# Will this change to a Trainium2 kernel pass its check?

The kernel runs 3 model parts in a row (eva02, sana, gemma270) on the 8 cores of one Trainium2 chip. It is written with Tile and Bass and kept as a source tree under src/, which a build step joins into one file. The check builds it, runs it in the instruction-level simulator with the race detector on, and compares the outputs with a reference. The source before the change passes.

## The change

~~~diff
--- a/src/common/consts.py
+++ b/src/common/consts.py
@@ -18,6 +18,7 @@
     for name, n, dtype in (("ones", 128, BF16), ("ones32", 128, FP32), ("zero", 8, FP32), ("minus_half", 16, FP32), ("spare", 8, FP32)):
         c[name] = shelf.put(name, [128, n], dtype)
     c["hot"] = shelf.put("hot", [128, 4, 128], BF16)
+    c["spare_row"] = c["hot"].rearrange("p a b -> p (a b)")
 def load(m, lane):
     table = m.nc.inline_tensor(np.concatenate([np.eye(128, dtype=np.float32), swap_matrix()], axis=1), name="eye_swap")
     m.preload("Exp")
@@ -78,8 +79,7 @@
             whole = source.shape[0] // 128
             batch.add(lane, self.raw[at : at + whole, :], source[0 : whole * 128].rearrange("(n p) -> n p", p=128))
             if whole < n:
-                rest = source[whole * 128 :]
-                batch.add(lane, self.raw[at + whole : at + n, 0 : rest.shape[0]], rest.unsqueeze(0))
+                batch.add(lane, self.raw[at + whole : at + n, :], source[-128 + source.shape[0] :].unsqueeze(0))
         self.loaded = batch.all
     def turn(self, bank):
         m = self.m
--- a/src/common/norm.py
+++ b/src/common/norm.py
@@ -1,7 +1,6 @@
 from concourse import mybir
 from src.common.arena import FP32
 OP = mybir.AluOpType
-ACT = mybir.ActivationFunctionType
 def rsqrt(m, out, var, eps, after):
     m.dve.wait(after)
     m.pool.wait(m.dve.mark(m.nc.vector.tensor_scalar(out, var, eps, None, OP.add)), m.const["ones_at"])
@@ -13,23 +12,16 @@
         self.stats = shelf.put(f"{name}_stats", [128, pieces, 6], FP32)
         self.mv = shelf.put(f"{name}_mv", [128, 2], FP32)
         self.rstd = shelf.put(f"{name}_rstd", [128, 1], FP32)
-        self.nmr = shelf.put(f"{name}_nmr", [128, 1], FP32)
     def piece(self, i, view, *after):
         self.m.dve.wait(*after)
         self.last = self.m.dve.mark(self.m.nc.vector.bn_stats(self.stats[:, i, :], view))
         return self.last
-    def close(self, eps, for_act=True):
+    def close(self, eps):
         m, v = self.m, self.m.nc.vector
         m.dve.wait(self.last)
-        flat = self.stats.rearrange("p a b -> p (a b)")
-        self.ready = rsqrt(m, self.rstd, self.mv[:, 1:2], eps, m.dve.mark(v.bn_aggr(self.mv, flat)))
-        m.dve.wait(self.ready)
-        if for_act:
-            self.ready_act = m.dve.mark(v.tensor_scalar(self.nmr, self.mv[:, 0:1], self.rstd, -1.0, OP.mult, OP.mult))
-    def rows_dve(self, out, in_):
+        self.joined = m.dve.mark(v.bn_aggr(self.mv, self.stats.rearrange("p a b -> p (a b)")))
+        self.ready = rsqrt(m, self.rstd, self.mv[:, 1:2], eps, self.joined)
+    def rows(self, out, in_):
         self.m.dve.wait(self.ready)
         return self.m.dve.mark(self.m.nc.vector.tensor_scalar(out, in_, self.mv[:, 0:1], self.rstd, OP.subtract, OP.mult))
-    def rows_act(self, out, in_):
-        self.m.act.wait(self.ready_act)
-        return self.m.act.mark(self.m.nc.scalar.activation(out, in_, ACT.Identity, bias=self.nmr, scale=self.rstd))
 
--- a/src/common/stream.py
+++ b/src/common/stream.py
@@ -32,6 +32,11 @@
         load = self.by_name[name]
         self.m.pe.wait(load.ready)
         return self.view(load, part)
+    def use_all(self, name, n):
+        load = self.by_name[name]
+        self.m.pe.wait(load.ready)
+        tiles = sum(shape[1] for _, shape, _ in load.parts)
+        return self.slots[load.slot][:, 0 : tiles * n].rearrange("p (k n) -> p k n", n=n)
     def done(self, name, mark):
         self.by_name[name].freed = mark
     def hold(self, name, *marks):
--- a/src/common/turn.py
+++ b/src/common/turn.py
@@ -12,8 +12,8 @@
 def out_scaled(m, lane, bank, pieces, after):
     lane.wait(after)
     marks = []
-    for at, dst, scale, bias in pieces:
-        src = m.psum.half_words(bank)[0 : dst.shape[0], at : at + dst.shape[1]]
+    for at, dst, scale, bias, *rows in pieces:
+        src = m.psum.half_words(bank)[rows[0] if rows else slice(0, 128), at : at + dst.shape[1]]
         if lane is m.act:
             inst = m.nc.scalar.activation(dst, src, ACT.Identity, bias=bias, scale=scale)
         else:
@@ -27,17 +27,14 @@
     mark = lane.mark(inst)
     m.bank_free(mark, bank)
     return mark
-def own_tokens(m, z, z_marks, out, tiles, banks, scale, bias):
-    marks = [None] * tiles
-    for base in range(0, tiles, 8):
-        for half, lane in ((0, m.act), (1, m.dve)):
-            mine = [k for k in range(base + half, min(base + 8, tiles), 2)]
-            if not mine:
-                continue
-            bank = banks[(base // 8 * 2 + half) % len(banks)]
-            done = blocks(m, bank, [z[:, k * 128 : (k + 1) * 128] for k in mine], [z_marks(k) for k in mine])
-            pieces = [(i * 128, out[:, k, :], scale(k), bias(k)) for i, k in enumerate(mine)]
-            for k, mark in zip(mine, out_scaled(m, lane, bank, pieces, done)):
-                marks[k] = mark
-    return marks
+def normalized(m, moments, x, z, out, pieces, scale, bias, again=()):
+    marks = {}
+    for ks, bank, lane in pieces:
+        cols = slice(ks[0] * 128, ks[-1] * 128 + 128)
+        done = moments.rows(z[:, cols], x[:, cols])
+        turned = blocks(m, bank, [z[:, k * 128 : (k + 1) * 128] for k in ks], [done])
+        places = [(i, k) for i, k in enumerate(ks)] + [(ks.index(b), k) for b, k in again if b in ks]
+        got = out_scaled(m, lane, bank, [(i * 128, out[:, k, :], scale(k), bias(k)) for i, k in places], turned)
+        marks |= {k: mark for (_, k), mark in zip(places, got)}
+    return [marks[k] for k in sorted(marks)]
 
--- /dev/null
+++ b/src/common/warm.py
@@ -0,0 +1,7 @@
+def keep(m, bank, count, *after):
+    m.pe.wait(*after)
+    m.bank_wait(bank)
+    for _ in range(count):
+        inst = m.nc.tensor.matmul(m.psum.bank(bank), m.const["eye"], m.const["spare_row"], start=True, stop=True)
+    m.bank_free(m.pe.mark(inst), bank)
+
--- a/src/eva02/attend.py
+++ b/src/eva02/attend.py
@@ -60,17 +60,17 @@
         peaks.find(m, L, 0, tile, 2 * (tile % 3))
         if tile == 4:
             peaks.to_row(m, L, 0, 0, 6)
-    peaks.find(m, L, 1, 0, 4)
+    peaks.find(m, L, 1, 0, 4, False)
     peaks.to_row(m, L, 0, 1, 7)
     after_rows()
     scores(m, L, 0)
     scores(m, L, 1)
-    peaks.find(m, L, 1, 1, 6)
+    peaks.find(m, L, 1, 1, 6, False)
     for step in range(16):
         values(m, L, step)
         if step < 6:
             scores(m, L, step + 2)
-            peaks.find(m, L, 1, step + 2, 6)
+            peaks.find(m, L, 1, step + 2, 6, False)
         elif step == 6:
             peaks.to_row(m, L, 1, 0, 6)
             peaks.to_row(m, L, 1, 1, 7)
--- a/src/eva02/config.py
+++ b/src/eva02/config.py
@@ -6,6 +6,6 @@
 CHUNK = 448
 HID_CHUNKS = HID // CHUNK
 HID_KT = -(-HID // 128)
-LAST = HID - 128 * (HID_KT - 1)
+OLD = 128 * HID_KT - HID
 SCORE_SCALE = 0.125
 
--- a/src/eva02/ffn.py
+++ b/src/eva02/ffn.py
@@ -33,21 +33,17 @@
     m.dve.wait(last)
     L.half_at = getattr(L, "half_at", []) + [m.dve.mark(m.nc.vector.bn_aggr(L.half[:, g, :], L.stats[g].rearrange("p a b -> p (a b)")))]
     L.peer_half_at = getattr(L, "peer_half_at", []) + [m.exchange.to_peer(f"half{g}", L.half_peer[1 - g], L.half[:, g, :], [L.half_at[g]])]
-def down(m, L, rows, g, base, between=lambda i: None):
-    marks = [None, None]
-    for i in range(4):
-        last = i == 3
-        ks = (9, 10) if last else range(3 * i, 3 * i + 3)
-        parts = [m.stream.use(f"e_down{i}", p) for p in range(2 if last else 1)]
-        rhs = (lambda k, cols: parts[k - 9][:, cols]) if last else (lambda k, cols: parts[0][:, k - 3 * i, cols])
-        lhs = lambda k: L.zhT[0 : (C.LAST if k == 10 else 128), g, k, :]
-        for half in range(2):
-            cols = slice(half * 512, half * 512 + 512)
-            bias = rows.row("eva02_b_down", half * 512, half * 512 + 512) if last and g == 0 else None
-            marks[half] = dense.group(m, base + half, 512, lhs, lambda k: rhs(k, cols), ks, bias, lambda k: L.zhT_at[g][k], i == 0, last)
-        if g == 0:
-            m.stream.done(f"e_down{i}", marks[1])
-        between(i)
+def down(m, L, rows, g, base, between=lambda half: None):
+    marks = []
+    views = [m.stream.use_all(f"e_down{i}", C.D) for i in range(4)]
+    for half in range(2):
+        cols = slice(half * 512, half * 512 + 512)
+        bias = rows.row("eva02_b_down", half * 512, half * 512 + 512) if g == 0 else None
+        rhs = lambda k: views[k // 3][:, k % 3, cols]
+        marks.append(dense.group(m, base + half, 512, lambda k: L.zhT[:, g, k, :], rhs, range(C.HID_KT), bias, lambda k: L.zhT_at[g][k]))
+        between(half)
+    for i in range(4 if g == 0 else 0):
+        m.stream.done(f"e_down{i}", marks[1])
     return marks
 def send_part(m, L, marks, base):
     sent = []
--- a/src/eva02/hidden.py
+++ b/src/eva02/hidden.py
@@ -24,14 +24,14 @@
         L.zh_at[g].append(m.dve.mark(inst))
 def turned(m, L, g, cols, banks, lanes):
     L.zhT_at[g] = [None] * C.HID_KT
+    spans = [(k * 128, k * 128 + 128) for k in range(C.HID_KT - 1)] + [(C.HID - 128, C.HID)]
     for i, (bank, lane) in enumerate(zip(banks, lanes)):
         ks = range(4 * i, min(4 * i + 4, C.HID_KT))
-        blocks = [L.zh[:, g, k * 128 : min((k + 1) * 128, C.HID)] for k in ks]
-        done = turn.blocks(m, bank, blocks, [L.zh_at[g][min((ks[-1] * 128 + 127) // C.CHUNK, C.HID_CHUNKS - 1)]])
+        done = turn.blocks(m, bank, [L.zh[:, g, a:b] for a, b in spans[ks[0] : ks[-1] + 1]], [L.zh_at[g][(spans[ks[-1]][1] - 1) // C.CHUNK]])
         pieces = []
         for j, k in enumerate(ks):
-            n = blocks[j].shape[1]
-            pieces.append((j * 128, L.zhT[0:n, g, k, :], cols.col("eva02_g_hid", k)[0:n, :], cols.col("eva02_b_hid", k)[0:n, :]))
+            rows = slice(C.OLD if k == C.HID_KT - 1 else 0, 128)
+            pieces.append((j * 128, L.zhT[rows, g, k, :], cols.col("eva02_g_hid", k)[rows, :], cols.col("eva02_b_hid", k)[rows, :], rows))
         for k, mark in zip(ks, turn.out_scaled(m, lane, bank, pieces, done)):
             L.zhT_at[g][k] = mark
 
--- a/src/eva02/layer.py
+++ b/src/eva02/layer.py
@@ -1,3 +1,5 @@
+from src.common import warm
+from src.eva02 import config as C
 from src.eva02 import attend, ffn, hidden, norm_in, project, qkv, rope, tokens
 def fill(m, L):
     g, pool = m.nc.gpsimd, m.pool
@@ -8,6 +10,9 @@
             pool.wait(pool.mark(g.memset(L.arm[n][other, h, :], value)))
     L.arm_filled = pool.so_far
     L.va_ones = pool.mark(g.memset(L.va, 1.0))
+def clear_old(m, L):
+    for g in range(2):
+        m.dve.mark(m.nc.vector.memset(L.zhT[0 : C.OLD, g, C.HID_KT - 1, :], 0.0))
 def begin(m, L):
     L.rstd_at, L.z_at, L.turned, L.hT_at = {}, {}, {}, {0: [], 1: []}
     L.raw_at, L.products_at, L.turn_free, L.turns, L.arm_at, L.row_at, L.peak_at, L.mix_at = {}, {}, [None, None], 0, {}, {}, {}, {}
@@ -44,15 +49,17 @@
     rope.combine(m, L, "q", 1)
     qkv.keep_v(m, L, 1)
 def rest(m, L, cols, rows, with_half):
+    clear_old(m, L)
     marks = project.project(m, L, rows)
     project.residual(m, L, marks)
     project.turn_own(m, L, cols)
     ffn.gate_up(m, L, rows)
     L.zh_at, L.zhT_at = {}, {}
     hidden.normalize(m, L, 1)
+    warm.keep(m, 3, 8, L.half_at[1])
     hidden.turned(m, L, 1, cols, (4, 5, 6), (m.act, m.dve, m.act))
     hidden.normalize(m, L, 0)
-    own_turned = lambda i: i == 1 and hidden.turned(m, L, 0, cols, (7, 4, 5), (m.act, m.dve, m.act))
+    own_turned = lambda half: half == 0 and hidden.turned(m, L, 0, cols, (7, 4, 5), (m.act, m.dve, m.act))
     marks = ffn.down(m, L, rows, 1, 0, own_turned)
     ffn.send_part(m, L, marks, 0)
     m.stream.hold("s_o0", L.part_at)
--- a/src/eva02/peaks.py
+++ b/src/eva02/peaks.py
@@ -1,22 +1,26 @@
 from concourse import mybir
 OP = mybir.AluOpType
 ROW = (64, 0)
-def find(m, L, h, tile, pair):
-    q, k = L.arm["q"], L.arm["k"]
+def find(m, L, h, tile, pair, whole=True):
+    q, k, v = L.arm["q"], L.arm["k"], m.nc.vector
+    done = []
     for half in range(2):
         m.pe.wait(L.arm_at["q", tile // 4], L.arm_at["k", half])
         m.bank_wait(pair + half)
         rhs = k[:, h, half * 512 : half * 512 + 512]
-        inst = m.nc.tensor.matmul(m.psum.bank(pair + half), q[:, h, tile * 128 : (tile + 1) * 128], rhs, start=True, stop=True)
-    m.dve.wait(m.pe.mark(inst))
-    both = m.psum.banks(pair, 2).rearrange("p a b -> p (a b)")
-    mark = L.peak_at[h, tile] = m.dve.mark(m.nc.vector.tensor_reduce(L.peak[:, h, tile : tile + 1], both, mybir.AxisListType.X, OP.max))
-    m.bank_free(mark, pair, pair + 1)
+        done.append(m.pe.mark(m.nc.tensor.matmul(m.psum.bank(pair + half), q[:, h, tile * 128 : (tile + 1) * 128], rhs, start=True, stop=True)))
+    for half in range(1 if whole else 2):
+        m.dve.wait(done[1] if whole else done[half])
+        src = m.psum.banks(pair, 2).rearrange("p a b -> p (a b)") if whole else m.psum.bank(pair + half)
+        mark = m.dve.mark(v.tensor_reduce(L.peak[:, h, tile, half : half + 1], src, mybir.AxisListType.X, OP.max))
+        m.bank_free(mark, *((pair, pair + 1) if whole else (pair + half,)))
+    L.peak_at[h, tile] = mark
 def to_row(m, L, h, half, bank):
     tiles = range(half * 4, half * 4 + 4)
     four = slice(half * 4, half * 4 + 4)
-    m.pool.wait(L.peak_at[h, tiles[-1]])
-    m.pe.wait(m.pool.mark(m.nc.gpsimd.tensor_copy(L.peak16[:, h, four], L.peak[:, h, four])))
+    m.dve.wait(L.peak_at[h, tiles[-1]])
+    first, second = L.peak[:, h, four, 0], L.peak[:, h, four, h]
+    m.pe.wait(m.dve.mark(m.nc.vector.tensor_tensor(L.peak16[:, h, four], first, second, OP.max)))
     m.bank_wait(bank)
     row = slice(ROW[h], ROW[h] + 1)
     for i, t in enumerate(tiles):
--- a/src/eva02/plan.py
+++ b/src/eva02/plan.py
@@ -15,7 +15,7 @@
         self.arm = {"q": w.put("qa", [128, 2, C.TOKENS], BF16), "k": w.put("ka", [128, 2, C.TOKENS], BF16)}
         self.va = w.put("va", [128, 8, 2, 66], BF16)
         self.p = w.put("p", [128, 3, C.TOKENS], BF16)
-        self.peak = w.put("peak", [128, 2, 8], FP32)
+        self.peak = w.put("peak", [128, 2, 8, 2], FP32)
         self.peak16 = w.put("peak16", [128, 2, 8], BF16)
         self.over = w.put("over", [128, 2, 8], FP32)
         self.mix = w.put("mix", [128, 8, 128], BF16)
@@ -55,7 +55,7 @@
             out.append(Load(f"e_{n}{c}", [(0, [128, C.KT, C.CHUNK], ktiles(w[n], c * C.CHUNK, (c + 1) * C.CHUNK))]))
     for i in range(3):
         out.append(Load(f"e_down{i}", [(0, [128, 3, C.D], ktiles(w["down"][i * 384 : (i + 1) * 384, :], 0, C.D))]))
-    tail = [(0, [128, C.D], w["down"][1152:1280, :]), (C.D, [C.LAST, C.D], w["down"][1280:1344, :])]
+    tail = [(0, [128, 1, C.D], ktiles(w["down"][1152:1280, :], 0, C.D)), (C.D, [128, 1, C.D], ktiles(w["down"][C.HID - 128 :, :], 0, C.D))]
     out.append(Load("e_down3", tail))
     return out
 
--- a/src/eva02/project.py
+++ b/src/eva02/project.py
@@ -1,21 +1,18 @@
 from concourse import mybir
-from src.common import dense, turn
+from src.common import dense, turn, warm
 from src.common.norm import Moments
 from src.eva02 import config as C
 OP = mybir.AluOpType
 def trade(m, L):
     L.recv_at = m.exchange.spread("mix", L.recv, L.mixT, L.mixT_at, rearrange="R p (S t) -> S p R t")
 def project(m, L, rows):
-    marks = [None, None]
+    marks = []
+    views = [m.stream.use(f"e_o{i}") for i in range(3)]
+    for half in range(2):
+        cols = slice(half * 512, half * 512 + 512)
+        bias = rows.row("eva02_b_o", half * 512, half * 512 + 512)
+        marks.append(dense.group(m, half, 512, lambda k: L.recv[:, k, :], lambda k: views[k // 3][:, k % 3, cols], range(8), bias, lambda k: L.recv_at))
     for i in range(3):
-        w = m.stream.use(f"e_o{i}")
-        ks = range(i * 3, min(i * 3 + 3, 8))
-        for half in range(2):
-            cols = slice(half * 512, half * 512 + 512)
-            bias = rows.row("eva02_b_o", half * 512, half * 512 + 512) if i == 2 else None
-            marks[half] = dense.group(
-                m, half, 512, lambda k: L.recv[:, k, :], lambda k: w[:, k - i * 3, cols], ks, bias, lambda k: L.recv_at, i == 0, i == 2
-            )
         m.stream.done(f"e_o{i}", marks[1])
     return marks
 def residual(m, L, marks):
@@ -27,14 +24,14 @@
         done = m.dve.mark(m.nc.vector.tensor_tensor(L.x1[:, cols], m.psum.bank(half), L.own[:, cols], OP.add))
         m.bank_free(done, half)
         L.mo.piece(half, L.x1[:, cols], done)
+        warm.keep(m, 7, 4, marks[half], done)
     L.mo.close(C.EPS)
-    L.z_own = [L.mo.rows_dve(L.z[:, 0:512], L.x1[:, 0:512]), L.mo.rows_act(L.z[:, 512:1024], L.x1[:, 512:1024])]
+    warm.keep(m, 7, 4, L.mo.joined)
 def turn_own(m, L, cols):
     m.act.wait(cols.ready)
     m.dve.wait(cols.ready)
-    own = turn.own_tokens(
-        m, L.z, lambda k: L.z_own[k // 4], L.zT[0], C.KT, (2, 3), lambda k: cols.col("eva02_g_m", k), lambda k: cols.col("eva02_b_m", k)
-    )
-    peer = m.exchange.to_peer("zT", L.zT[1], L.zT[0], own[-2:])
+    pieces = [((0, 1, 2, 3), 2, m.act), ((4, 5, 6, 7), 3, m.dve)]
+    own = turn.normalized(m, L.mo, L.x1, L.z, L.zT[0], pieces, lambda k: cols.col("eva02_g_m", k), lambda k: cols.col("eva02_b_m", k))
+    peer = m.exchange.to_peer("zT", L.zT[1], L.zT[0], [own[3], own[7]])
     L.zT_at = [own, [peer] * C.KT]
 
--- a/src/gemma270/layer.py
+++ b/src/gemma270/layer.py
@@ -1,9 +1,8 @@
 from src.gemma270 import attend, ffn, project, qkv
-def attention(m, L, y1_at, meanwhile):
+def attention(m, L, y1_at):
     qkv.tokens(m, L, y1_at)
     qkv.project(m, L)
     qkv.heads(m, L)
-    meanwhile()
     attend.scores(m, L)
     attend.softmax(m, L)
     attend.values(m, L)
--- a/src/sana/config.py
+++ b/src/sana/config.py
@@ -5,7 +5,7 @@
 CHUNKS = D // CHUNK
 UP = [(a, min(a + CHUNK, HID)) for a in range(0, HID, CHUNK)]
 HID_KT = -(-HID // 128)
-LAST = HID - 128 * (HID_KT - 1)
+OLD = 128 * HID_KT - HID
 WITH_SUM = HEAD + 1
 GROUPS = HEADS // 4
 STATE = GROUPS * WITH_SUM
--- a/src/sana/ffn.py
+++ b/src/sana/ffn.py
@@ -3,38 +3,40 @@
 from src.sana import config as C
 OP = mybir.AluOpType
 ACT = mybir.ActivationFunctionType
+def clear_old(m, L):
+    for g in range(2):
+        m.dve.mark(m.nc.vector.memset(L.hidT[0 : C.OLD, g, C.HID_KT - 1, :], 0.0))
 def up(m, L, cols):
     L.hidT_at = [[None] * C.HID_KT for _ in range(2)]
     for g, tokens in enumerate((L.hT, L.hT_peer)):
         for c, (a, b) in enumerate(C.UP):
             w = m.stream.use(f"s_up{c}")
             bank = (4 * g + c) % 4
-            tiles = [slice(x, min(x + 128, b - a)) for x in range(0, b - a, 128)]
+            tiles = [slice(x, x + 128) for x in range(0, b - a - 127, 128)]
+            if tiles[-1].stop < b - a:
+                tiles.append(slice(b - a - 128, b - a))
             ready = lambda k: L.h2T_at[k] if g == 0 else L.peer_at
             done = dense.turned(m, bank, lambda k, t: w[:, k, t], lambda k: tokens[:, k, :], tiles, range(C.KT), ready)
             if g == 1:
                 m.stream.done(f"s_up{c}", done)
             m.act.wait(done, cols.ready)
-            for i, t in enumerate(tiles):
-                k, n = a // 128 + i, t.stop - t.start
-                src = m.psum.bank(bank)[0:n, i * 128 : (i + 1) * 128]
-                bias = cols.col("sana_b_mup", k)[0:n, :]
-                L.hidT_at[g][k] = m.act.mark(m.nc.scalar.activation(L.hidT[0:n, g, k, :], src, ACT.Gelu_apprx_tanh, bias=bias, scale=1.0))
+            for i in range(len(tiles)):
+                k = a // 128 + i
+                rows = slice(C.OLD if k == C.HID_KT - 1 else 0, 128)
+                src = m.psum.bank(bank)[rows, i * 128 : (i + 1) * 128]
+                bias = cols.col("sana_b_mup", k)[rows, :]
+                L.hidT_at[g][k] = m.act.mark(m.nc.scalar.activation(L.hidT[rows, g, k, :], src, ACT.Gelu_apprx_tanh, bias=bias, scale=1.0))
             m.bank_free(L.hidT_at[g][k], bank)
 def down(m, L, rows, g, base):
-    marks = [None] * 3
-    for i in range(4):
-        last = i == 3
-        parts = [m.stream.use(f"s_down{i}", p) for p in range(2 if last else 1)]
-        ks = (9, 10, 11) if last else range(3 * i, 3 * i + 3)
-        lhs = lambda k: L.hidT[0 : (C.LAST if k == 11 else 128), g, k, :]
-        for c in range(3):
-            cols = slice(c * C.CHUNK, (c + 1) * C.CHUNK)
-            bias = rows.row("sana_b_mdown", c * C.CHUNK, (c + 1) * C.CHUNK) if last and g == 0 else None
-            rhs = lambda k: parts[1][:, cols] if k == 11 else parts[0][:, k - 3 * i, cols]
-            marks[c] = dense.group(m, base + c, C.CHUNK, lhs, rhs, ks, bias, lambda k: L.hidT_at[g][k], i == 0, last)
-        if g == 0:
-            m.stream.done(f"s_down{i}", marks[2])
+    views = [m.stream.use_all(f"s_down{i}", C.D) for i in range(4)]
+    marks = []
+    for c in range(3):
+        cols = slice(c * C.CHUNK, (c + 1) * C.CHUNK)
+        bias = rows.row("sana_b_mdown", c * C.CHUNK, (c + 1) * C.CHUNK) if g == 0 else None
+        rhs = lambda k: views[k // 3][:, k % 3, cols]
+        marks.append(dense.group(m, base + c, C.CHUNK, lambda k: L.hidT[:, g, k, :], rhs, range(C.HID_KT), bias, lambda k: L.hidT_at[g][k]))
+    for i in range(4 if g == 0 else 0):
+        m.stream.done(f"s_down{i}", marks[2])
     return marks
 def send_part(m, L, marks, base):
     sent = []
--- a/src/sana/layer.py
+++ b/src/sana/layer.py
@@ -1,7 +1,9 @@
+from src.common import warm
 from src.sana import config as C, ffn, mix, norm_in, project, qkv
-def run(m, L, cols, rows, after_norm, meanwhile):
+def run(m, L, cols, rows, meanwhile):
     L.m1.close(C.EPS)
-    after_norm()
+    warm.keep(m, 7, 4)
+    warm.keep(m, 7, 4, L.m1.joined)
     norm_in.turned(m, L, cols)
     m.dve.mark(m.nc.vector.memset(L.part, 0.0))
     qkv.keys(m, L, rows)
@@ -11,6 +13,7 @@
     qkv.queries(m, L, cols)
     mix.total(m, L, got)
     meanwhile()
+    ffn.clear_old(m, L)
     mix.shares(m, L)
     project.project(m, L, rows)
     project.turned(m, L, cols)
--- a/src/sana/norm_in.py
+++ b/src/sana/norm_in.py
@@ -7,18 +7,10 @@
         L.m1.piece(2, L.y0[:, 0:128], after)
     L.m1.piece(half, L.y0[:, half * 512 : half * 512 + 512], after)
 def turned(m, L, cols):
-    z_at = [L.m1.rows_dve(L.z[:, 0:512], L.y0[:, 0:512]), L.m1.rows_act(L.z[:, 512:1024], L.y0[:, 512:1024])]
-    L.hT_at = [None] * C.KT
-    g = lambda k: cols.col("sana_g_a", k)
-    b = lambda k: cols.col("sana_b_a", k)
-    for half, lane in ((0, m.act), (1, m.dve)):
-        mine = list(range(half, 8, 2))
-        lane.wait(cols.ready)
-        done = turn.blocks(m, 4 + half, [L.z[:, k * 128 : (k + 1) * 128] for k in mine], z_at)
-        pieces = [(i * 128, L.hT[:, k, :], g(k), b(k)) for i, k in enumerate(mine)]
-        if half == 0:
-            mine.append(8)
-            pieces.append((0, L.hT[:, 8, :], g(8), b(8)))
-        for k, mark in zip(mine, turn.out_scaled(m, lane, 4 + half, pieces, done)):
-            L.hT_at[k] = mark
+    m.act.wait(cols.ready)
+    m.dve.wait(cols.ready)
+    pieces = [((0, 1, 2, 3), 4, m.act), ((4, 5, 6, 7), 5, m.dve)]
+    L.hT_at = turn.normalized(
+        m, L.m1, L.y0, L.z, L.hT, pieces, lambda k: cols.col("sana_g_a", k), lambda k: cols.col("sana_b_a", k), [(0, 8)]
+    )
 
--- a/src/sana/plan.py
+++ b/src/sana/plan.py
@@ -43,7 +43,7 @@
         out.append(Load(f"s_up{c}", [(0, [128, C.KT, b - a], ktiles(w["mup"], a, b))]))
     for i in range(3):
         out.append(Load(f"s_down{i}", [(0, [128, 3, C.D], ktiles(w["mdown"][i * 384 : (i + 1) * 384, :], 0, C.D))]))
-    tail = [(0, [128, 2, C.D], ktiles(w["mdown"][1152:1408, :], 0, C.D)), (2 * C.D, [C.LAST, C.D], w["mdown"][1408:1440, :])]
+    tail = [(0, [128, 2, C.D], ktiles(w["mdown"][1152:1408, :], 0, C.D)), (2 * C.D, [128, 1, C.D], ktiles(w["mdown"][C.HID - 128 :, :], 0, C.D))]
     out.append(Load("s_down3", tail))
     return out
 
--- a/src/sana/project.py
+++ b/src/sana/project.py
@@ -1,5 +1,5 @@
 from concourse import mybir
-from src.common import dense, turn
+from src.common import dense, turn, warm
 from src.common.norm import Moments
 from src.sana import config as C
 OP = mybir.AluOpType
@@ -17,13 +17,13 @@
                 mark = m.dve.mark(m.nc.vector.tensor_tensor(L.x1[:, lo:hi], m.psum.bank(c)[:, lo - a : hi - a], y, OP.add))
         m.bank_free(mark, c)
         L.m2.piece(c, L.x1[:, a:b], mark)
+    warm.keep(m, 7, 4, mark)
     L.m2.close(C.EPS)
+    warm.keep(m, 7, 4, L.m2.joined)
 def turned(m, L, cols):
-    z = [L.m2.rows_dve(L.z[:, 0:640], L.x1[:, 0:640]), L.m2.rows_act(L.z[:, 640:1152], L.x1[:, 640:1152])]
     m.act.wait(cols.ready)
     m.dve.wait(cols.ready)
-    own = L.h2T_at = turn.own_tokens(
-        m, L.z, lambda k: z[k // 5], L.hT, C.KT, (4, 5, 6, 7), lambda k: cols.col("sana_g_m", k), lambda k: cols.col("sana_b_m", k)
-    )
-    L.peer_at = m.exchange.to_peer("s_hT", L.hT_peer, L.hT, own[-2:])
+    pieces = [((0, 1, 2), 4, m.act), ((3, 4, 5), 5, m.dve), ((6, 7, 8), 6, m.act)]
+    L.h2T_at = turn.normalized(m, L.m2, L.x1, L.z, L.hT, pieces, lambda k: cols.col("sana_g_m", k), lambda k: cols.col("sana_b_m", k))
+    L.peer_at = m.exchange.to_peer("s_hT", L.hT_peer, L.hT, [L.h2T_at[5], L.h2T_at[8]])
 
--- a/src/schedule.py
+++ b/src/schedule.py
@@ -62,20 +62,21 @@
         eva02.rest(m, E, cols, rows, lambda half, mark: norm_in.moments(m, S, half, mark))
         load_cache(m, G, "v", [E.recv_at])
         m.stream.issue(upto="s_up0")
+        there = [m.exchange.to_first("y0", y0_all, E.y, E.y_at)]
     with m.section("sana"):
         m.preload("Gelu_apprx_tanh")
-        there = []
         def while_state_travels():
             gemma_tables.build(m, G, gcols)
             for i in range(len(cache.GROUPS)):
                 cache.turn_keys(m, G, i, 3 + i % 4, (m.act, m.dve)[i % 2])
-        sana.run(m, S, scols, rows, lambda: there.append(m.exchange.to_first("y0", y0_all, E.y, E.y_at)), while_state_travels)
+        sana.run(m, S, scols, rows, while_state_travels)
         m.stream.issue()
         m.exchange.await_at_first(there[0], y0_all)
     store(nc, outs[0], y0_all, E.y)
     with m.section("gemma270_attention"):
         m.preload("Exp")
-        gemma.attention(m, G, S.y_at, lambda: there.append(m.exchange.to_first("y1", y1_all, S.y, [S.y_at])))
+        there.append(m.exchange.to_first("y1", y1_all, S.y, [S.y_at]))
+        gemma.attention(m, G, S.y_at)
         m.exchange.await_at_first(there[1], y1_all)
     store(nc, outs[1], y1_all, S.y)
     with m.section("gemma270_rest"):
~~~

## Review

The diff adds sana ffn.clear_old, a DVE memset of the first C.OLD rows of L.hidT's last k-tile, with no wait in front of it, right after meanwhile() in src/sana/layer.py. A matching memset on L.zhT sits in src/eva02/layer.py. Where are hidT and zhT placed, and which lines read or write them?

~~~text
$ grep -rnE 'hidT|zhT\b|hidT_at|clear_old' src
src/sana/plan.py:26:        self.hidT = w3.put("hidT", [128, 2, C.HID_KT, 128], BF16)
src/sana/ffn.py:7:    L.hidT_at = [[None] * C.HID_KT for _ in range(2)]
src/sana/ffn.py:22:                L.hidT_at[g][k] = m.act.mark(m.nc.scalar.activation(L.hidT[0:n, g, k, :], src, ACT.Gelu_apprx_tanh, bias=bias, scale=1.0))
src/sana/ffn.py:23:            m.bank_free(L.hidT_at[g][k], bank)
src/sana/ffn.py:30:        lhs = lambda k: L.hidT[0 : (C.LAST if k == 11 else 128), g, k, :]
src/sana/ffn.py:35:            marks[c] = dense.group(m, base + c, C.CHUNK, lhs, rhs, ks, bias, lambda k: L.hidT_at[g][k], i == 0, last)
src/eva02/plan.py:37:        self.zhT = f.put("zhT", [128, 2, C.HID_KT, 128], BF16)
src/eva02/ffn.py:43:        lhs = lambda k: L.zhT[0 : (C.LAST if k == 10 else 128), g, k, :]
src/eva02/hidden.py:34:            pieces.append((j * 128, L.zhT[0:n, g, k, :], cols.col("eva02_g_hid", k)[0:n, :], cols.col("eva02_b_hid", k)[0:n, :]))
~~~

The grep put hidT at src/sana/plan.py:26 on a shelf called w3 and zhT at src/eva02/plan.py:37 on a shelf f; the readers and writers listed are in the two ffn.py files and hidden.py. Which tiles share bytes with hidT on the shelves around line 26 of src/sana/plan.py, and where does w3 begin?

~~~text
$ cat -n src/sana/plan.py | sed -n '1,50p'
1	from src.common.arena import BF16, FP32, Shelf, region_start
2	from src.common.stream import Load
3	from src.sana import config as C
4	Y0_AT = 27904
5	class Plan:
6	    def __init__(self, m, y0):
7	        self.y0 = y0
8	        assert y0.tensor.manual_sbuf_range[0] == region_start("work") + Y0_AT
9	        w = Shelf(m.sbuf, "s", "work")
10	        self.z = w.put("z", [128, C.D], BF16)
11	        self.hT = w.put("hT", [128, C.KT, 128], BF16)
12	        self.x1 = w.put("x1", [128, C.D], FP32)
13	        self.mix = w.put("mix", [128, C.D], BF16)
14	        self.mixT = w.put("mixT", [128, C.KT, 128], BF16)
15	        self.part = w.put("part", [128, 8 * C.SHARE], FP32)
16	        self.total = w.put("total", [128, C.SHARE], BF16)
17	        self.den = w.put("den", [128, 4, C.GROUPS], FP32)
18	        self.shelf = w
19	        mark = w.at + 1024
20	        w2 = Shelf(m.sbuf, "s", "work", mark)
21	        self.k = w2.put("k", [128, C.D], BF16)
22	        self.v = w2.put("v", [128, C.HEADS, C.WITH_SUM], BF16)
23	        self.qT = w2.put("qT", [128, C.KT, 128], BF16)
24	        assert w2.at <= Y0_AT, w2.at
25	        w3 = Shelf(m.sbuf, "s", "work", mark)
26	        self.hidT = w3.put("hidT", [128, 2, C.HID_KT, 128], BF16)
27	        self.y = w3.put("y", [128, C.D], BF16)
28	        self.sent = w3.put("sent", [128, C.D], BF16)
29	        assert w3.at <= Y0_AT, w3.at
30	        self.hT_peer = m.exchange.box("s_hT_peer", [128, C.KT, 128], BF16)
31	        self.part_peer = m.exchange.box("s_part_peer", [128, C.D], BF16)
32	        self.shares = m.exchange.box("s_shares", [128, 8, C.SHARE], FP32)
33	        self.state = m.exchange.box("s_state", [128, 8 * C.SHARE], BF16)
34	def ktiles(w, a, b):
35	    return w[:, a:b].rearrange("(k p) n -> p k n", p=128)
36	def loads(ins):
37	    w = {k: ins["sana_w_" + k] for k in ("q", "k", "v", "o", "mup", "mdown")}
38	    out = []
39	    for n in "kvqo":
40	        for c in range(C.CHUNKS):
41	            out.append(Load(f"s_{n}{c}", [(0, [128, C.KT, C.CHUNK], ktiles(w[n], c * C.CHUNK, (c + 1) * C.CHUNK))]))
42	    for c, (a, b) in enumerate(C.UP):
43	        out.append(Load(f"s_up{c}", [(0, [128, C.KT, b - a], ktiles(w["mup"], a, b))]))
44	    for i in range(3):
45	        out.append(Load(f"s_down{i}", [(0, [128, 3, C.D], ktiles(w["mdown"][i * 384 : (i + 1) * 384, :], 0, C.D))]))
46	    tail = [(0, [128, 2, C.D], ktiles(w["mdown"][1152:1408, :], 0, C.D)), (2 * C.D, [C.LAST, C.D], w["mdown"][1408:1440, :])]
47	    out.append(Load("s_down3", tail))
48	    return out
~~~

Lines 20 to 28 put k, v and qT on shelf w2 and hidT, y and sent on w3, both starting at the same mark, so hidT overlays k, v and qT. The memset of clear_old comes in the diff before mix.shares. Which lines in src/sana/mix.py, imported by the layer hunk, read v or qT, and in which function?

~~~text
$ cat -n src/sana/mix.py | sed -n '1,70p'
1	from concourse import mybir
2	from src.common import turn
3	from src.sana import config as C
4	OP = mybir.AluOpType
5	def trade(m, L):
6	    return m.exchange.spread("shares", L.shares, L.part, [L.part_at], rearrange="R p (S c) -> S p R c")
7	def total(m, L, got):
8	    m.dve.wait(got)
9	    with m.nc.allow_low_precision("the sum is fp32, the result is a matmul operand"):
10	        inst = m.nc.vector.tensor_reduce(L.total, L.shares.rearrange("p r c -> p c r"), mybir.AxisListType.X, OP.add)
11	    L.state_at = m.exchange.spread("state", L.state, L.total, [m.dve.mark(inst)], repeat="R p c -> S p (R c)")
12	    m.stream.hold("s_down0", L.state_at)
13	def shares(m, L):
14	    v, t = m.nc.vector, m.nc.tensor
15	    m.pe.wait(L.state_at, L.qT_at)
16	    inst = [None] * 4
17	    for j in range(4):
18	        m.bank_wait(j)
19	    for g in range(C.GROUPS):
20	        for j in range(4):
21	            rows, at = slice(32 * j, 32 * j + 32), slice(g * C.WITH_SUM, (g + 1) * C.WITH_SUM)
22	            inst[j] = t.matmul(m.psum.bank(j)[:, at], L.qT[rows, g, :], L.state[rows, at], start=True, stop=True)
23	    done = [m.pe.mark(i) for i in inst]
24	    sums = [m.psum.bank(j, C.STATE).rearrange("p (g e) -> p g e", e=C.WITH_SUM) for j in range(4)]
25	    for j in range(4):
26	        m.dve.wait(done[j])
27	        mark = m.dve.mark(v.tensor_scalar(L.den[:, j, :], sums[j][:, :, C.HEAD], C.MIX_EPS, None, OP.add))
28	    m.dve.wait(mark)
29	    m.dve.wait(m.dve.mark(v.reciprocal(L.den, L.den)))
30	    out = L.mix.rearrange("p (g j e) -> p g j e", j=4, e=C.HEAD)
31	    for j in range(4):
32	        over = L.den[:, j, :].unsqueeze(2).to_broadcast([128, C.GROUPS, C.HEAD])
33	        mark = m.dve.mark(v.tensor_tensor(out[:, :, j, :], sums[j][:, :, 0 : C.HEAD], over, OP.mult))
34	        m.bank_free(mark, j)
35	    L.mixT_at = []
36	    for bank, lane, ks in ((4, m.act, range(0, 5)), (5, m.dve, range(5, 9))):
37	        done = turn.blocks(m, bank, [L.mix[:, k * 128 : (k + 1) * 128] for k in ks], [mark])
38	        src = m.psum.half_words(bank, len(ks) * 128).rearrange("p (k t) -> p k t", t=128)
39	        L.mixT_at.append(turn.out_plain(m, lane, L.mixT[:, ks[0] : ks[-1] + 1, :], src, bank, done))
~~~

The shelf overlay of k, v, qT by hidT at src/sana/plan.py lines 20 to 28 stands as the leading risk; its byte sizes depend on constants the plan lines name only as C.D, C.KT, C.HID_KT, C.HEADS and C.WITH_SUM. What values do D, KT, HEADS, WITH_SUM and HID have in src/sana/config.py, which the diff edits?

~~~text
$ cat -n src/sana/config.py | sed -n '1,20p'
1	D, HID, HEADS, HEAD = 1152, 2880 // 2, 36, 32
2	EPS, MIX_EPS = 1e-5, 1e-6
3	KT = D // 128
4	CHUNK = 384
5	CHUNKS = D // CHUNK
6	UP = [(a, min(a + CHUNK, HID)) for a in range(0, HID, CHUNK)]
7	HID_KT = -(-HID // 128)
8	LAST = HID - 128 * (HID_KT - 1)
9	WITH_SUM = HEAD + 1
10	GROUPS = HEADS // 4
11	STATE = GROUPS * WITH_SUM
12	SHARE = -(-STATE // 8)
13	Y_WIDTH = 1024
~~~

mix.py line 22 has PE read all groups of L.qT, after waits on state_at and qT_at at line 15, so the earlier memset may hit live qT bytes; config gives D 1152, 36 heads, HID 1440, hence OLD = 12*128-1440 = 96. Does Shelf.put, imported from src/common/arena.py, align or register overlays in a way that shifts or orders these bytes?

~~~text
$ cat -n src/common/arena.py | sed -n '1,60p'
1	from concourse import mybir
2	FP32, BF16 = mybir.dt.float32, mybir.dt.bfloat16
3	WIDTH = {FP32: 4, BF16: 2}
4	BASE, END = 16512, 228320
5	SLOT_BYTES, SLOTS = 7168, 15
6	REGIONS = {
7	    "const": 10624,
8	    "ring": SLOT_BYTES * SLOTS,
9	    "early": 34816,
10	    "mail": 15616,
11	}
12	REGIONS["work"] = END - BASE - sum(REGIONS.values())
13	def region_start(name):
14	    at = BASE
15	    for key, size in REGIONS.items():
16	        if key == name:
17	            return at
18	        at += size
19	    raise KeyError(name)
20	class Sbuf:
21	    def __init__(self, nc):
22	        self.nc = nc
23	        self.placed = {}
24	        nc.alloc_sbuf_tensor("slab", [128, END - BASE], mybir.dt.uint8)
25	        assert nc.sbuf_base == END, nc.sbuf_base
26	    def place(self, name, shape, dtype, region, offset):
27	        n = WIDTH[dtype]
28	        for d in shape[1:]:
29	            n *= d
30	        assert offset % 32 == 0 and offset + n <= REGIONS[region], f"{name}: {offset}+{n} > {REGIONS[region]}"
31	        at = region_start(region) + offset
32	        self.placed[name] = self.nc.alloc_sbuf_tensor_at(name, list(shape), dtype, offset=at)[:]
33	        return self.placed[name]
34	    def touched(self, instructions):
35	        aps = [getattr(a, "bass_ap", None) for i in instructions for a in (*i.ins, *i.outs)]
36	        names = {a.tensor.name for a in aps if a is not None}
37	        return [t for t in self.placed.values() if t.tensor.name in names]
38	class Shelf:
39	    def __init__(self, sbuf, prefix, region, offset=0):
40	        self.sbuf, self.prefix, self.region, self.at = sbuf, prefix, region, offset
41	    def put(self, name, shape, dtype):
42	        n = WIDTH[dtype]
43	        for d in shape[1:]:
44	            n *= d
45	        t = self.sbuf.place(f"{self.prefix}_{name}", shape, dtype, self.region, self.at)
46	        self.at += -(-n // 32) * 32
47	        return t
48	class Psum:
49	    def __init__(self, nc):
50	        self.t = nc.alloc_psum_tensor("banks", [128, 8, 512], FP32)
51	        self.free = [None] * 8
52	    def bank(self, b, cols=512):
53	        return self.t[:, b, 0:cols]
54	    def banks(self, b, n):
55	        return self.t[:, b : b + n, :]
56	    def half_words(self, b, cols=1024):
57	        return self.t[:, b, :].bitcast(BF16)[:, 0:cols]
~~~

Put rounds sizes to 32 and gives each tile a fixed address: from mark, k ends at 2304, v at 2304+2400=4704, qT spans 4704 to 7008, and hidT g=1 k=11 spans 23*256=5888 to 6144, inside qT groups 4 and 5. Does anything besides explicit waits order accesses, through Sbuf.touched, the section or Tile's critical blocks?

~~~text
$ grep -rnE 'touched\(|def section|critical|def mark|def wait|race|def exchange|qT_at|\.qT\b|memset|def bank_wait' src
src/sana/mix.py:15:    m.pe.wait(L.state_at, L.qT_at)
src/sana/mix.py:22:            inst[j] = t.matmul(m.psum.bank(j)[:, at], L.qT[rows, g, :], L.state[rows, at], start=True, stop=True)
src/sana/layer.py:6:    m.dve.mark(m.nc.vector.memset(L.part, 0.0))
src/sana/plan.py:23:        self.qT = w2.put("qT", [128, C.KT, 128], BF16)
src/sana/qkv.py:20:    m.dve.mark(m.nc.vector.memset(L.v[:, :, C.HEAD : C.WITH_SUM], 1.0))
src/sana/qkv.py:38:    L.qT_at = []
src/sana/qkv.py:46:            mark = m.act.mark(m.nc.scalar.activation(L.qT[:, c * 3 + t, :], src, ACT.Relu, bias=cols.col("sana_b_q", c * 3 + t), scale=1.0))
src/sana/qkv.py:48:        L.qT_at.append(mark)
src/common/arena.py:34:    def touched(self, instructions):
src/common/machine.py:12:    def mark(self, inst):
src/common/machine.py:19:    def wait(self, *marks):
src/common/machine.py:55:    def section(self, name):
src/common/machine.py:61:        with self.tc.tile_critical(name=name, done=done):
src/common/machine.py:65:            mine = [*self.sbuf.touched(body), self.psum.t[:]]
src/common/machine.py:73:    def bank_wait(self, bank):
src/common/consts.py:30:        c["ones_at"] = m.pool.mark(nc.gpsimd.memset(c[name], value))
src/common/consts.py:34:    m.dve.wait(m.dve.mark(nc.vector.memset(hot, 0.0)))
src/common/consts.py:36:        c["hot_at"] = m.dve.mark(nc.vector.memset(hot[32 * i : 32 * i + 1, i, :], 1.0))
src/common/consts.py:45:        self.zeroed = self.m.pool.mark(self.m.nc.gpsimd.memset(self.t, 0.0))
src/common/consts.py:70:        self.zeroed = self.m.pool.mark(self.m.nc.gpsimd.memset(self.raw, 0.0))
src/eva02/layer.py:8:            pool.wait(pool.mark(g.memset(L.arm[n][other, h, :], value)))
src/eva02/layer.py:10:    L.va_ones = pool.mark(g.memset(L.va, 1.0))
~~~

The grep showed qT written by ACT at qkv.py line 46, read by PE at mix.py line 22, and a section opening one tile_critical at machine.py line 61. How do mark, wait and the section in src/common/machine.py order accesses: does a DVE mark without a wait hold back for PE's reads, and does the section touch anything inside its body?

~~~text
$ cat -n src/common/machine.py | sed -n '1,80p'
1	from contextlib import contextmanager
2	from concourse import mybir
3	from src.common import arena
4	class Lane:
5	    def __init__(self, tc, engine, name):
6	        self.e = engine
7	        self.sem = tc.alloc_semaphore(f"{name}_count")
8	        self.n, self.seen, self.section = 0, {}, None
9	    def enter(self, section):
10	        self.n, self.section = 0, section
11	        self.seen = {k: v for k, v in self.seen.items() if k[1] is None}
12	    def mark(self, inst):
13	        inst.then_inc(self.sem, 1)
14	        self.n += 1
15	        return (self.sem, self.n, self.section)
16	    @property
17	    def so_far(self):
18	        return (self.sem, self.n, self.section)
19	    def wait(self, *marks):
20	        for m in marks:
21	            if isinstance(m, list):
22	                self.wait(*m)
23	            elif m is not None and m[2] in (None, self.section):
24	                sem, value, section = m
25	                key = (id(sem), section)
26	                if self.seen.get(key, 0) < value:
27	                    self.e.wait_ge(sem, value)
28	                    self.seen[key] = value
29	class Batch:
30	    def __init__(self, tc, name):
31	        self.sem = tc.alloc_semaphore(name)
32	        self.n = 0
33	    def add(self, lane, out, in_):
34	        lane.e.dma_start(out=out, in_=in_).then_inc(self.sem, 16)
35	        self.n += 16
36	    @property
37	    def all(self):
38	        return (self.sem, self.n, None)
39	class Machine:
40	    def __init__(self, tc, ins):
41	        nc = tc.nc
42	        self.tc, self.nc, self.ins = tc, nc, ins
43	        self.pe = Lane(tc, nc.tensor, "pe")
44	        self.act = Lane(tc, nc.scalar, "act")
45	        self.dve = Lane(tc, nc.vector, "dve")
46	        self.pool = Lane(tc, nc.gpsimd, "pool")
47	        self.sp = Lane(tc, nc.sync, "sp")
48	        self.lanes = (self.pe, self.act, self.dve, self.pool, self.sp)
49	        self.sbuf = arena.Sbuf(nc)
50	        self.psum = arena.Psum(nc)
51	        self.const = {}
52	        self.stream = None
53	        self.exchange = None
54	    @contextmanager
55	    def section(self, name):
56	        done = {}
57	        for lane in self.lanes:
58	            lane.enter(name)
59	        self.psum.free = [None] * 8
60	        before = {i.name for i in self.nc.all_instructions()}
61	        with self.tc.tile_critical(name=name, done=done):
62	            self.also = {}
63	            yield self
64	            body = [i for i in self.nc.all_instructions() if i.name not in before]
65	            mine = [*self.sbuf.touched(body), self.psum.t[:]]
66	            for lane in self.lanes[:4]:
67	                if lane.n:
68	                    done[(lane.sem, lane.n)] = mine
69	            for (sem, value, _), tensors in self.also.items():
70	                done[(sem, value)] = tensors
71	    def preload(self, function):
72	        self.nc.scalar.preload_act_table(getattr(mybir.ActivationFunctionType, function))
73	    def bank_wait(self, bank):
74	        self.pe.wait(self.psum.free[bank])
75	    def bank_free(self, mark, *banks):
76	        for b in banks:
77	            self.psum.free[b] = mark
~~~

Lane.wait (lines 19 to 28) makes an engine wait for a mark, while mark just increments a semaphore and counts, so clear_old's memset, with no wait between it and PE's qT read, is unordered with that read except by chance. Section exit declares tiles to Tile afterwards. In lib/concourse, how are overlapping tensors, data races and stale reads reported, and which comes first?

~~~text
$ grep -rnE '[Rr]ace.?(cond|detect|err)|DataRace|RaceError|data race|uninitiali|stale|unwritten|overwritten' lib/concourse
(library or docs, not printed)
~~~

The matches in lib/concourse did not show the order of reports. Do the docs pages say how the simulator judges two engines that touch overlapping SBUF bytes with no semaphore between them, and how tensors sharing bytes are read?

~~~text
$ grep -rnE '[Rr]ace|another tensor|unwritten|uninitiali[sz]ed|alloc_sbuf_tensor_at' docs
(library or docs, not printed)
~~~

Those docs lines did not show how the simulator judges overlapping bytes; the matches were chiefly about trace pages. The eva02 half of clear_old is still open: its memset of zhT's rows 0 to OLD comes first in rest. Where does shelf f begin in src/eva02/plan.py, line 37's file, and which other tiles share zhT's bytes?

~~~text
$ cat -n src/eva02/plan.py | sed -n '1,60p'
1	from src.common.arena import BF16, FP32, Shelf
2	from src.eva02 import config as C
3	from src.common.stream import Load
4	class Plan:
5	    def __init__(self, m):
6	        s, place = m.sbuf, m.sbuf.place
7	        self.x = place("e_x", [128, 8, C.D], BF16, "early", 0)
8	        self.hT = place("e_hT", [128, C.KT, C.TOKENS], BF16, "early", 16384)
9	        w = Shelf(s, "e", "work")
10	        self.cosT = w.put("cosT", [128, C.TOKENS], BF16)
11	        self.sinT = w.put("sinT", [128, C.TOKENS], BF16)
12	        self.raw = {"q": w.put("qb", [128, C.TOKENS], BF16), "k": w.put("kb", [128, C.TOKENS], BF16)}
13	        self.t1 = w.put("t1", [128, 2, 512], BF16)
14	        self.t2 = w.put("t2", [128, 2, 512], BF16)
15	        self.arm = {"q": w.put("qa", [128, 2, C.TOKENS], BF16), "k": w.put("ka", [128, 2, C.TOKENS], BF16)}
16	        self.va = w.put("va", [128, 8, 2, 66], BF16)
17	        self.p = w.put("p", [128, 3, C.TOKENS], BF16)
18	        self.peak = w.put("peak", [128, 2, 8], FP32)
19	        self.peak16 = w.put("peak16", [128, 2, 8], BF16)
20	        self.over = w.put("over", [128, 2, 8], FP32)
21	        self.mix = w.put("mix", [128, 8, 128], BF16)
22	        self.trig = w.put("trig", [128, 2, 8, 32], BF16)
23	        self.xstats = w.put("xstats", [128, 8, 2, 6], FP32)
24	        self.mv = w.put("mv", [128, 8, 2], FP32)
25	        self.rstd = w.put("rstd", [128, 8], FP32)
26	        self.mixT = place("e_mixT", [128, C.TOKENS], BF16, "work", 38368)
27	        self.own = place("e_own", [128, C.D], BF16, "work", 40416)
28	        self.recv = m.exchange.box("e_recv", [128, 8, 128], BF16)
29	        f = Shelf(s, "f", "work")
30	        self.x1 = f.put("x1", [128, C.D], FP32)
31	        self.z = f.put("z", [128, C.D], BF16)
32	        self.zT = [f.put("zT", [128, C.KT, 128], BF16), m.exchange.box("f_zT_peer", [128, C.KT, 128], BF16)]
33	        self.silu = f.put("silu", [128, 2, C.CHUNK], FP32)
34	        self.hid = f.put("hid", [128, 2, C.HID], FP32)
35	        self.zh = f.put("zh", [128, 2, C.HID], BF16)
36	        self.y = f.put("y", [128, C.D], BF16)
37	        self.zhT = f.put("zhT", [128, 2, C.HID_KT, 128], BF16)
38	        self.part = f.put("part", [128, C.D], BF16)
39	        self.stats = [f.put(f"stats{g}", [128, C.HID_CHUNKS, 6], FP32) for g in range(2)]
40	        self.half = f.put("half", [128, 2, 2], FP32)
41	        self.both = f.put("both", [128, 2, 4], FP32)
42	        self.hrstd = f.put("hrstd", [128, 2], FP32)
43	        self.half_peer = [m.exchange.box(f"f_half_peer{g}", [128, 2], FP32) for g in range(2)]
44	        self.part_peer = m.exchange.box("f_part_peer", [128, C.D], BF16)
45	        self.ffn_shelf = f
46	def ktiles(w, a, b):
47	    return w[:, a:b].rearrange("(k p) n -> p k n", p=128)
48	def loads(ins):
49	    w = {k: ins["eva02_w_" + k] for k in ("q", "k", "v", "o", "gate", "up", "down")}
50	    out = [Load("e_qkv", [(i * 1024, [128, 8, 128], ktiles(w[n], 0, 128)) for i, n in enumerate("qkv")])]
51	    for i, (a, b) in enumerate(((0, 3), (3, 6), (6, 8))):
52	        out.append(Load(f"e_o{i}", [(0, [128, b - a, C.D], ktiles(w["o"][a * 128 : b * 128, :], 0, C.D))]))
53	    for c in range(C.HID_CHUNKS):
54	        for n in ("gate", "up"):
55	            out.append(Load(f"e_{n}{c}", [(0, [128, C.KT, C.CHUNK], ktiles(w[n], c * C.CHUNK, (c + 1) * C.CHUNK))]))
56	    for i in range(3):
57	        out.append(Load(f"e_down{i}", [(0, [128, 3, C.D], ktiles(w["down"][i * 384 : (i + 1) * 384, :], 0, C.D))]))
58	    tail = [(0, [128, C.D], w["down"][1152:1280, :]), (C.D, [C.LAST, C.D], w["down"][1280:1344, :])]
59	    out.append(Load("e_down3", tail))
60	    return out
~~~

With D 1024 and TOKENS likely 1024, zhT lies at 29952 to 35584 and its cleared k=10 slots at 32512 to 32768 and 35328 to 35584; shelf w with the larger peak likely ends at 32512, so eva02 tiles do not overlap there. Does lib/concourse define the race check by address and happens-before, or by tensor name?

~~~text
$ grep -rnE 'class \w*Race|def \w*race\w*\(|[Hh]appens.before|vector.clock|not synchroni[sz]ed|belongs to another|no longer owns|[Rr]ace.*(overlap|address|byte)' lib/concourse
(library or docs, not printed)
~~~

The grep gave class RaceDetector at race_detector.pyi line 112 and its exceptions at lines 41 and 42, and take_overlapping_pairs at bass_interp.py line 2513, but not the rule itself. Does the stub say whether accesses through differently named overlapping tensors are compared by address, and whether an unordered write and read raise a race before a stale read is reported?

~~~text
$ cat -n lib/concourse/race_detector.pyi | sed -n '100,179p'
(library or docs, not printed)
~~~

The stub lines did not show whether accesses are compared by address or whether a stale read is reported first, so that stays open. The main hazard is an unordered DVE write into bytes that PE still reads as qT. Which failure does the check report for it?

## Verdict

1. The change zero-fills the unused rows of the last hidden k-tile and multiplies all 128 rows. In sana/layer.py, ffn.clear_old is placed before mix.shares.
2. src/sana/plan.py lines 20 to 28 start shelves w2 (k, v, qT) and w3 (hidT) at one mark. With D=1152, HEADS=36, WITH_SUM=33 and rounding to 32 bytes, k is 2304 bytes and v 2400, so qT spans 4704 to 7008. The g=1 memset writes 23*256=5888 to 6144, inside qT groups 4 and 5, rows 0 to 95 (OLD=12*128-1440=96).
3. mix.shares reads those rows on PE (mix.py line 22). Its waits are state_at and qT_at (line 15) and bank_wait. state_at derives from the DVE reduction in total, issued before the memset, so it proves nothing about the memset.
4. Previously the listed hidT writer was the Gelu activation of up, and no early memset existed. Now the memset has no wait; Lane.mark only increments, and the section adds no order inside its body (machine.py lines 12 to 28, 55 to 70). The memset and the PE read are unordered.
5. In eva02, zhT's cleared slots start at 32512, where the enlarged shelf w likely ends, so no overlap with its tiles was found.
6. Open: the warm matmuls on bank 7, the other work-region tiles, and whether a stale read is reported first. The race weighs most; if the memset lands before the reads, zeros would replace queries.

Forecast: data race.

## The check

~~~text
tile_stack_eva02_sana_gemma270.py: 42 modules, 1771 lines
E   concourse.bass_interp.WorkerRaceCondition: Worker process crashed during simulation: 1 (exit code 1), 2 (exit code 1), 3 (exit code 1), 4 (exit code 1), 5 (exit code 1), 6 (exit code 1), 7 (exit code 1), 8 (exit code 1)
E   Worker 1 raised bass_rust.RaceCondition: Single-core race (core 0)
E   READ(timed_kernel/s_qT_146) without proper synchronization with prior op WRITE(timed_kernel/s_hidT_147) which is DVE instruction #182, but this READ is only synchronized with DVE instructions through #178.
E   Prior Instruction I-3222 : DVE Memset out=[dt.uint32@timed_kernel/s_hidT_147_set+1472:[[1536, 96], [1, 64]]] mode=Const constant=0  update:S[dve_count]++1 layer=timed_kernel
E   Current Instruction I-3241 :  PE Matmult out=[dt.float32@banks_set+132:[[4096, 128], [1, 33]]] in=[dt.bfloat16@timed_kernel/s_state_153_set+132:[[304, 32], [1, 33]], dt.bfloat16@timed_kernel/s_qT_146_set+512:[[1152, 32], [1, 128]]] start_tensor_calc=True stop_tensor_calc=True tile_size=(32, 128) tile_position=(0, 0)  layer=timed_kernel
E   Prior WRITE AP: PhysicalAccessPattern(ap=[[1536, 96], [1, 64]], offset=1472, dtype=dt.uint32, dynamic_ap_info=None, memref='timed_kernel/s_hidT_147', memsetref='timed_kernel/s_hidT_147_set', shape_register=None, bass_ap=None)
E   Current READ AP: PhysicalAccessPattern(ap=[[1152, 32], [1, 128]], offset=512, dtype=dt.bfloat16, dynamic_ap_info=None, memref='timed_kernel/s_qT_146', memsetref='timed_kernel/s_qT_146_set', shape_register=None, bass_ap=None)
E   Shadow view of prior WRITE:1433
E   Shadow view of current READ:1491
E   Prior Instruction Traceback:
E     File "test_sim_stack_eva02_sana_gemma270.py", line 1161, in test_tile_stack_eva02_sana_gemma270
E       _rtest()
E     File "test_sim_stack_eva02_sana_gemma270.py", line 867, in test_tile_stack_eva02_sana_gemma270
E       _ret = tile_stack_eva02_sana_gemma270_kernel(tc, ins, outs)
E     File "src/main.py:13, in tile_stack_eva02_sana_gemma270_kernel
E       schedule__program(tc, ins, outs)
E     File "src/schedule.py:72, in schedule__program
E       sana_layer__run(m, S, scols, rows, while_state_travels)
E     File "src/sana/layer.py:16, in sana_layer__run
E       sana_ffn__clear_old(m, L)
E     File "src/sana/ffn.py:8, in sana_ffn__clear_old
E       m.dve.mark(m.nc.vector.memset(L.hidT[0 : sana_config__OLD, g, sana_config__HID_KT - 1, :], 0.0))
E   Current Instruction Traceback:
E     File "test_sim_stack_eva02_sana_gemma270.py", line 1161, in test_tile_stack_eva02_sana_gemma270
E       _rtest()
E     File "test_sim_stack_eva02_sana_gemma270.py", line 867, in test_tile_stack_eva02_sana_gemma270
E       _ret = tile_stack_eva02_sana_gemma270_kernel(tc, ins, outs)
E     File "src/main.py:13, in tile_stack_eva02_sana_gemma270_kernel
E       schedule__program(tc, ins, outs)
E     File "src/schedule.py:72, in schedule__program
E       sana_layer__run(m, S, scols, rows, while_state_travels)
E     File "src/sana/layer.py:17, in sana_layer__run
E       sana_mix__shares(m, L)
E     File "src/sana/mix.py:22, in sana_mix__shares
E       inst[j] = t.matmul(m.psum.bank(j)[:, at], L.qT[rows, g, :], L.state[rows, at], start=True, stop=True)
E   caused by RuntimeError: in instruction I-3241: OpDebugInfo(OpDebugInfoData { op_name: None, tensorizer_id: None, filename: Some("tile_stack_eva02_sana_gemma270.py"), lineno: Some(1536), bass_funcname: Some("sana_mix__shares"), kernel_name: Some("test_tile_stack_eva02_sana_gemma270:timed_kernel"), 
E   (The other workers' errors are in this exception's `raised`, and on stderr.)
1 failed
~~~

## Finding the cause

The run answered with a data race: PE's read of qT in mix.py line 22 is synchronized with DVE through #178, while the hidT memset from ffn.py line 8 is DVE #182. The traceback names sana/layer.py lines 16 and 17. In which order do the calls stand there, and where is DVE past the qT reads?

~~~text
$ cat -n src/sana/layer.py | sed -n '1,35p'
1	from src.common import warm
2	from src.sana import config as C, ffn, mix, norm_in, project, qkv
3	def run(m, L, cols, rows, meanwhile):
4	    L.m1.close(C.EPS)
5	    warm.keep(m, 7, 4)
6	    warm.keep(m, 7, 4, L.m1.joined)
7	    norm_in.turned(m, L, cols)
8	    m.dve.mark(m.nc.vector.memset(L.part, 0.0))
9	    qkv.keys(m, L, rows)
10	    qkv.values(m, L, rows)
11	    qkv.state(m, L)
12	    got = mix.trade(m, L)
13	    qkv.queries(m, L, cols)
14	    mix.total(m, L, got)
15	    meanwhile()
16	    ffn.clear_old(m, L)
17	    mix.shares(m, L)
18	    project.project(m, L, rows)
19	    project.turned(m, L, cols)
20	    ffn.up(m, L, cols)
21	    ffn.send_part(m, L, ffn.down(m, L, rows, 1, 4), 4)
22	    ffn.finish(m, L, ffn.down(m, L, rows, 0, 0), 0)
~~~

Layer lines 14 to 20 show clear_old at line 16 ahead of shares at 17, with project.turned and ffn.up after it. Moving the memset behind shares needs PE to learn of it before down reads hidT. Does turn.blocks in src/common/turn.py, which normalized calls per the diff, make PE wait for the later DVE mark?

~~~text
$ cat -n src/common/turn.py | sed -n '1,40p'
1	from concourse import mybir
2	OP = mybir.AluOpType
3	ACT = mybir.ActivationFunctionType
4	def blocks(m, bank, sources, after=()):
5	    m.pe.wait(m.const["eye_at"], *after)
6	    m.bank_wait(bank)
7	    out = m.psum.half_words(bank)
8	    for i, src in enumerate(sources):
9	        n = src.shape[1]
10	        inst = m.nc.tensor.transpose(out[0:n, i * 128 : i * 128 + src.shape[0]], src, m.const["eye"][0 : src.shape[0], 0 : src.shape[0]])
11	    return m.pe.mark(inst)
12	def out_scaled(m, lane, bank, pieces, after):
13	    lane.wait(after)
14	    marks = []
15	    for at, dst, scale, bias, *rows in pieces:
16	        src = m.psum.half_words(bank)[rows[0] if rows else slice(0, 128), at : at + dst.shape[1]]
17	        if lane is m.act:
18	            inst = m.nc.scalar.activation(dst, src, ACT.Identity, bias=bias, scale=scale)
19	        else:
20	            inst = m.nc.vector.tensor_scalar(dst, src, scale, bias, OP.mult, OP.add)
21	        marks.append(lane.mark(inst))
22	    m.bank_free(marks[-1], bank)
23	    return marks
24	def out_plain(m, lane, dst, src, bank, after):
25	    lane.wait(after)
26	    inst = m.nc.scalar.copy(dst, src) if lane is m.act else m.nc.vector.tensor_copy(dst, src)
27	    mark = lane.mark(inst)
28	    m.bank_free(mark, bank)
29	    return mark
30	def normalized(m, moments, x, z, out, pieces, scale, bias, again=()):
31	    marks = {}
32	    for ks, bank, lane in pieces:
33	        cols = slice(ks[0] * 128, ks[-1] * 128 + 128)
34	        done = moments.rows(z[:, cols], x[:, cols])
35	        turned = blocks(m, bank, [z[:, k * 128 : (k + 1) * 128] for k in ks], [done])
36	        places = [(i, k) for i, k in enumerate(ks)] + [(ks.index(b), k) for b, k in again if b in ks]
37	        got = out_scaled(m, lane, bank, [(i * 128, out[:, k, :], scale(k), bias(k)) for i, k in places], turned)
38	        marks |= {k: mark for (_, k), mark in zip(places, got)}
39	    return [marks[k] for k in sorted(marks)]
~~~

turn.py lines 5 and 35 show that PE waits for the DVE mark of moments.rows, which comes after the memset once that sits behind shares; mix.py line 26 makes DVE wait for PE's qT reads. Does the kernel pass with the two calls in sana/layer.py lines 16 and 17 exchanged?

The detector names PE's read of s_qT at src/sana/mix.py line 22 against DVE Memset #182 into s_hidT, with PE knowing DVE through #178. Shelves w2 and w3 in src/sana/plan.py start at one mark, so the g=1 last k-tile of hidT (5888 to 6144) lies inside qT (4704 to 7008). The change put ffn.clear_old at src/sana/layer.py line 16, ahead of mix.shares, while qT is still to be read; neither side waits for the other. Behind mix.shares, DVE has waited for done[0] to done[3] of the qT matmuls (mix.py lines 23 to 26), so the memset follows them. PE later waits for the DVE mark of moments.rows (turn.py lines 34, 35 and 5), ordering the memset before down reads hidT.

~~~diff
--- a/src/sana/layer.py
+++ b/src/sana/layer.py
@@ -13,8 +13,8 @@
     qkv.queries(m, L, cols)
     mix.total(m, L, got)
     meanwhile()
+    mix.shares(m, L)
     ffn.clear_old(m, L)
-    mix.shares(m, L)
     project.project(m, L, rows)
     project.turned(m, L, cols)
     ffn.up(m, L, cols)
~~~

The kernel likely passes: the memset now runs after the qT reads that DVE waited for, and PE learns of it through the later normalization marks before down reads the cleared rows. A remaining risk lies in the parts of the change not read, such as the eva02 clearing and the warm matmuls.

~~~text
tile_stack_eva02_sana_gemma270.py: 42 modules, 1771 lines
Relative error of output 0 in the simulator: 4.702e-03
Relative error of output 1 in the simulator: 4.268e-03
Relative error of output 2 in the simulator: 5.590e-03
1 passed
~~~

The fix was run again with one part left out at a time (lines of the changed kernel):
- src/sana/layer.py:16: needed; without it: E   AttributeError: 'sana_plan__Plan' object has no attribute 'mixT_at'
- src/sana/layer.py:17: needed; without it: E   concourse.bass_interp.WorkerRaceCondition: Worker process crashed during simulation: 1 (exit code 1), 2 (exit code 1), 3 (exit code 1), 4 (exit code 1), 5 (exit code 1), 6 (exit code 1), 7 (exit c

## Why

In src/sana/plan.py, shelves w2 and w3 start at one mark, so hidT overlays k, v and part of qT; the g=1 slot of its last k-tile (bytes 5888 to 6144 from the mark) lies inside qT (4704 to 7008). The change called ffn.clear_old before mix.shares, whose PE matmuls still read qT (src/sana/mix.py line 22). The RaceCondition names this pair: the hidT memset is DVE #182, while the qT read is synchronized with DVE only through #178. With the two calls in src/sana/layer.py exchanged, the check passed; there DVE has waited for done[0] to done[3] of the qT matmuls before the memset.

In these runs, clearing hidT ahead of the reads of qT in shared bytes failed, while both passing versions first wrote hidT after mix.shares.

Read before the verdict: src/sana/plan.py:1-50, src/sana/mix.py:1-70, src/sana/config.py:1-20, src/common/arena.py:1-60, src/common/machine.py:1-80, src/eva02/plan.py:1-60, lib/concourse/race_detector.pyi:100-179.
